# Will this change to a Trainium2 kernel pass its check?

The kernel runs 3 model parts in a row (internlm, longf, tinymoe) on the 8 cores of one Trainium2 chip. It is written with Tile and Bass and kept as a source tree under src/, which a build step joins into one file. The check builds it, runs it in the instruction-level simulator with the race detector on, and compares the outputs with a reference. The source before the change passes.

## The change

~~~diff
--- a/src/longf/handover.py
+++ b/src/longf/handover.py
@@ -1,6 +1,6 @@
 from src.common.exchange import send_all
 from src.common.routes import order, rank
-from src.internlm.config import tile_of
+from src.internlm.config import UNITS, tile_of
 from src.longf.config import HALO, LOCAL_TILE, LOCAL_TOKEN, MATES, X_IN, X_OUT
 def tile(k, arm, j):
     g, t, s, me = k.nc.gpsimd, k.t, k.s, rank(arm)
@@ -20,6 +20,8 @@
         g.wait_ge(getattr(s, f"x2r{l}"), X_IN)
     l, lo = divmod(LOCAL_TOKEN[me], 128)
     g.tensor_copy(t.lown, t.lx[:, l, :, lo : lo + 64]).then_inc(s.xl, 1)
+def mix_out_sp(k, _):
+    k.nc.sync.wait_ge(k.s.me, UNITS)
 def part_out_sp(k, _):
     k.nc.sync.wait_ge(k.s.pc, 2)
 def halo_out_sp(k, _):
--- a/src/order/attention.py
+++ b/src/order/attention.py
@@ -85,17 +85,16 @@
     heads.pe(k, 4)
     attend.mix_pe(k, 6)
     attend.mix_pe(k, 7)
-    output.next_pe(k, 2, 3, [(s.ve, 4), (s.rp, 4)])
     attend.scores_pe(k, 8)
-    attend.scores_pe(k, 9, [(s.pc, 1)])
-    k.nc.tensor.wait_ge(s.ex, 9)
-    warm.pe(k, 2, 0)
+    attend.scores_pe(k, 9)
+    output.next_pe(k, 2, 0, [(s.ex, 9)])
     attend.turn_pe(k, 8)
     attend.turn_pe(k, 9)
     output.add_pe(k, 0, 5)
     output.add_pe(k, 1, 6)
     attend.mix_pe(k, 8)
     attend.mix_pe(k, 9)
+    k.nc.tensor.wait_ge(s.pc, 1)
     warm.pe(k, 4, 0)
     lproject.pe(k, 0, 0, (s.yb0, 2))
     lproject.pe(k, 1, 1, (s.ex, 10))
@@ -112,9 +111,9 @@
     heads.pe(k, 4)
     attend.mix_pe(k, 6)
     attend.mix_pe(k, 7)
-    output.next_pe(k, 0, 5, [(s.pc, 1)])
     attend.scores_pe(k, 8)
     attend.scores_pe(k, 9)
+    output.next_pe(k, 0, 5, [(s.pc, 1)])
     k.nc.tensor.wait_ge(s.ex, 9)
     warm.pe(k, 2, 0)
     attend.turn_pe(k, 8)
@@ -219,10 +218,10 @@
 def first_dve(k):
     attend.mixed_dve(k, 6)
     attend.mixed_dve(k, 7)
-    output.part_dve(k, 0, 3)
     attend.max_dve(k, 8)
     attend.max_dve(k, 9)
     attend.weigh(k, 8)
+    output.part_dve(k, 0, 0)
     attend.weigh(k, 9)
     output.next_dve(k, 0, 5)
     output.next_dve(k, 1, 6)
--- a/src/order/experts.py
+++ b/src/order/experts.py
@@ -3,7 +3,7 @@
 from src.longf import finish
 from src.tinymoe import down, enter, experts, plan, reduce
 def sp(k):
-    k.stream.window = 4
+    k.stream.window = plan.LONG
     plan.load_pieces(k, 9, 15)
 def pe(k):
     enter.spread_pe(k)
--- a/src/order/longf.py
+++ b/src/order/longf.py
@@ -5,15 +5,15 @@
 from src.tinymoe import gates
 from src.tinymoe import plan as mplan
 def sp(k):
-    k.stream.window = 2
     small = plan.small(k) + mplan.small(k)
     for c in range(12):
         plan.load_rows(k, *(("wo2", c, c + 1) if c < 6 else ("wu", c - 6, c - 5)))
         for part in small[c : c + 1] if c < 11 else small[c:]:
             k.stream.start(*part)
+    mix, part, halo, x = handover.mix_out_sp, handover.part_out_sp, handover.halo_out_sp, handover.out_sp
     mplan.run(k, *(
-        [(1, 0, 2), handover.part_out_sp, "full", (1, 2, 6), ("wd", 0, 6)],
-        [(1, 0, 1), handover.halo_out_sp, "full", (1, 1, 5), handover.out_sp, (1, 5, 6), ("wd", 0, 6), (2, 0, 2)],
+        [(1, 0, 4), mix, (1, 4, 6), ("wd", 0, 2), part, ("wd", 2, 6), (2, 0, 4)],
+        [(1, 0, 4), halo, (1, 4, 6), ("wd", 0, 2), x, ("wd", 2, 6), (2, 0, 5)],
     ))
 def pe(k):
     fill = [(b, lo, lo + 4) for b in range(4) for lo in (0, 4)]
--- a/src/order/mlp.py
+++ b/src/order/mlp.py
@@ -10,8 +10,8 @@
 def sp(k):
     mix, rows, part = scatter.out_sp, mlp.out_sp, parts.out_sp
     mplan.run(k, *(
-        [mix, "full", (2, 0, 6), rows, (3, 0, 6), (4, 0, 6), part, (5, 0, 5), enter.sent_sp, (5, 5, 6), (6, 0, 6), (7, 0, 6), (8, 0, 6)],
-        [mix, "full", (2, 2, 6), (3, 0, 2), rows, (3, 2, 6), (4, 0, 6), (5, 0, 3), part, (5, 3, 6), (6, 0, 6), (7, 0, 6), (8, 0, 6)],
+        [mix, (2, 4, 6), (3, 0, 5), rows, (3, 5, 6), (4, 0, 6), (5, 0, 6), part, "long", (6, 0, 3), (7, 0, 1), enter.sent_sp, (7, 1, 3), (8, 0, 4)],
+        [mix, (2, 5, 6), (3, 0, 6), rows, (4, 0, 6), (5, 0, 6), "long", (6, 0, 1), part, (6, 1, 3), (7, 0, 3), (8, 0, 4)],
     ))
 def pe(k):
     output.begin_pe(k)
--- a/src/tinymoe/plan.py
+++ b/src/tinymoe/plan.py
@@ -1,6 +1,6 @@
 from src.common.arena import LAST, R1, R2, R4, SLOTS
 from src.common.routes import IDS, rank
-from src.common.stream import RING, SHORT
+from src.common.stream import SHORT
 from src.common.types import BF, F32
 from src.internlm.config import MATES, MIX_OUT, PART_OUT, TILES, UNITS
 from src.internlm.norm import there
@@ -18,7 +18,7 @@
 LOCAL = "gp gq rq xs hp hw hr hs mg mu sl sb hd dw yy pd pa sm su".split()
 REMOTE = [*(f"x5r{r}" for r in range(3)), "x6r0", "x6r1", "x7r"]
 SENT = ["x5s", "x6s", "x7s"]
-EARLY = 9
+EARLY, LONG = 6, 4
 def room(k, j):
     s = k.s
     if j >= len(SLOTS):
@@ -60,10 +60,8 @@
     for arm in k.nc.sync.switch_core_id(n=IDS):
         k.stream.window = window
         for step in halves[rank(arm) // MATES]:
-            if step == "full":
-                k.stream.window = RING
-            elif step == "slow":
-                k.stream.window = 2
+            if step == "long":
+                k.stream.window = LONG
             elif isinstance(step, tuple):
                 (load_parts if isinstance(step[0], int) else load_rows)(k, *step)
             else:
~~~

## Review

The diff replaces the "full" and "slow" window steps of src/tinymoe/plan.py with "long" and sets EARLY, LONG = 6, 4 where EARLY was 9. This read follows that hunk: what does EARLY bound, how does room(k, j) guard a weight slot before it is overwritten, and what does run do with each step?

~~~text
$ cat -n src/tinymoe/plan.py | sed -n '1,80p'
1	from src.common.arena import LAST, R1, R2, R4, SLOTS
2	from src.common.routes import IDS, rank
3	from src.common.stream import RING, SHORT
4	from src.common.types import BF, F32
5	from src.internlm.config import MATES, MIX_OUT, PART_OUT, TILES, UNITS
6	from src.internlm.norm import there
7	from src.longf.config import X_OUT
8	from src.longf.plan import load_rows
9	from src.tinymoe.config import CHUNKS, PIECES
10	PLACES = {
11	    "h": (R1 + 41600, (128, 3, 12, 32), BF), "y2": (R2 + 28288, (96, 1536), BF), "part": (R2 + 3712, (128, 12, 96), BF),
12	    "sg": (R2 + 19072, (128, 2, 4, 96), F32), "hid3": (R2 + 12928, (128, 2, 4, 96), BF),
13	    "got": (R4, (128, 8, 96), BF), "goth": (R4 + 1536, (64, 8, 96), BF), "gm": (R4 + 6400, (128, 12), BF), "gt": (R4 + 6432, (96, 5), BF),
14	    "gtf": (R4 + 6464, (96, 5), F32), "gb": (R4 + 6496, (128, 5, 96), F32), "xn": (R4 + 8416, (128, 384), BF), "hown": (R4 + 9184, (64, 12, 32), BF), "hx": (R2 + 32128, (64, 3, 12, 32), BF),
15	    "tb": (R4 + 9952, (96, 192), BF), "onesf": (LAST, (64, 64), F32), "pickr": (LAST + 256, (64, 32), F32), "picked": (LAST + 384, (64, 12, 32), BF), "diag": (R2 + 19072, (96, 5, 96), BF),
16	    **{f"piece{j}": (SLOTS[j % len(SLOTS)], (128, 4, 1536) if kind == "down" else (128, 12, 512), BF) for j, (kind, _) in enumerate(PIECES)},
17	}
18	LOCAL = "gp gq rq xs hp hw hr hs mg mu sl sb hd dw yy pd pa sm su".split()
19	REMOTE = [*(f"x5r{r}" for r in range(3)), "x6r0", "x6r1", "x7r"]
20	SENT = ["x5s", "x6s", "x7s"]
21	EARLY = 9
22	def room(k, j):
23	    s = k.s
24	    if j >= len(SLOTS):
25	        return [(s.mg, 1), (s.mu, 1), (s.mg, 2)][j - len(SLOTS) : j - len(SLOTS) + 1]
26	    zone_a = [(s.tx, 2 * TILES), (s.sq, there(TILES - 1)), (s.acc, TILES)]
27	    units = [(s.pv, UNITS)]
28	    sends = [(s.nt, 2), (s.x1s, MIX_OUT), (s.x1ps, PART_OUT), (s.x2s, X_OUT)]
29	    return [[(s.tx, 6), (s.sq, 9)], [], zone_a, zone_a, units, units, [(s.lo, 1)], [(s.oo, 3)], [(s.oo, 3)], [(s.up, 3)], [(s.dn, 2), (s.yp, 2)], sends][j]
30	def small(k):
31	    parts = [(k.t.gt, k.ins["tinymoe_gates"][:]), (k.t.gm, k.ins["tinymoe_g_m"].rearrange("(p c) -> p c", c=CHUNKS))]
32	    return [(*k.stream.book(name, 1), *part) for name, part in zip(("gates", "gm"), parts)]
33	def parts_of(k, j):
34	    kind, e = PIECES[j]
35	    dst, src = getattr(k.t, f"piece{j}"), k.ins["tinymoe_w_" + kind][e]
36	    if kind == "down":
37	        src, step = src.rearrange("(f p) n -> p f n", p=128), 1
38	    else:
39	        src, step = src.rearrange("(p c) n -> p c n", c=CHUNKS), 2 if j < EARLY else 4
40	    return [(dst[:, c : c + step], src[:, c : c + step]) for c in range(0, dst.shape[1], step)]
41	def load_parts(k, j, lo, hi):
42	    name, parts = f"piece{j}", parts_of(k, j)
43	    if lo == 0:
44	        for sem, value in room(k, j):
45	            k.nc.sync.wait_ge(sem, value)
46	        if name not in k.stream.numbers:
47	            k.stream.book(name, len(parts))
48	    for n, part in list(zip(k.stream.numbers[name], parts))[lo:hi]:
49	        k.stream.start(n, *part, SHORT if j < EARLY else None)
50	def load_pieces(k, lo, hi):
51	    for j in range(lo, hi):
52	        load_parts(k, j, 0, CHUNKS)
53	def run(k, *halves):
54	    for j in dict.fromkeys(j for half in halves for j, *_ in (step for step in half if isinstance(step, tuple))):
55	        if isinstance(j, int) and f"piece{j}" not in k.stream.numbers:
56	            k.stream.book(f"piece{j}", len(parts_of(k, j)))
57	        elif not isinstance(j, int) and j not in k.stream.numbers:
58	            k.stream.book(j, 6)
59	    window = k.stream.window
60	    for arm in k.nc.sync.switch_core_id(n=IDS):
61	        k.stream.window = window
62	        for step in halves[rank(arm) // MATES]:
63	            if step == "full":
64	                k.stream.window = RING
65	            elif step == "slow":
66	                k.stream.window = 2
67	            elif isinstance(step, tuple):
68	                (load_parts if isinstance(step[0], int) else load_rows)(k, *step)
69	            else:
70	                step(k, rank(arm))
~~~

EARLY halves the step of gate and up pieces (lines 39, 49): at j below EARLY six parts and SHORT, else three parts and None. room is waited only when lo == 0, and run books numbers before its arms. From the import of RING and SHORT in plan.py line 3: how do book, start and window in src/common/stream.py use the numbers, and which semaphore does a reader wait on?

~~~text
$ cat -n src/common/stream.py | sed -n '1,70p'
1	from math import prod
2	RING, SHORT, BIG = 16, 1024, 2**15
3	class Stream:
4	    def __init__(self, nc, tc):
5	        self.nc, self.ring = nc, [tc.alloc_semaphore(f"ring{n}") for n in range(RING)]
6	        self.numbers, self.next, self.window, self.big = {}, 0, RING, set()
7	    def book(self, name, count):
8	        assert name not in self.numbers, name
9	        self.numbers[name] = range(self.next, self.next + count)
10	        self.next += count
11	        return self.numbers[name]
12	    def start(self, n, dst, src, cut=None):
13	        if n >= RING:
14	            self.there(self.nc.sync, n - RING)
15	        if prod(dst.shape) >= BIG:
16	            earlier = sorted(m for m in self.big if m < n)
17	            if self.window < RING and len(earlier) >= self.window:
18	                self.there(self.nc.sync, earlier[-self.window])
19	            self.big.add(n)
20	        self.nc.sync.dma_start(dst, src, max_dma_last_dim=cut).then_inc(self.ring[n % RING], 16)
21	    def load(self, name, *parts, cut=None):
22	        for n, (dst, src) in zip(self.book(name, len(parts)), parts):
23	            self.start(n, dst, src, cut)
24	    def wait(self, engine, *names):
25	        for name in names:
26	            for part in range(len(self.numbers[name])):
27	                self.wait_part(engine, name, part)
28	    def wait_part(self, engine, name, part):
29	        self.there(engine, self.numbers[name][part])
30	    def there(self, engine, n):
31	        engine.wait_ge(self.ring[n % RING], 16 * (n // RING + 1))
~~~

Stream shows that number n waits for n - 16 on its ring semaphore (lines 13-14, 31) and that, at a window below RING, a big transfer waits for the big one that lies window back, once there are that many (lines 15-18). Part counts hang on the kind of each piece, imported in plan.py line 9 from src/tinymoe/config.py. Which pieces are gate, up or down, and how many parts do pieces 1 to 14 then have?

~~~text
$ cat -n src/tinymoe/config.py | sed -n '1,40p'
1	WIDTH, FEATURES, TOKENS = 1536, 512, 96
2	EXPERTS = 5
3	CHUNKS = 12
4	BLOCKS = 4
5	SOURCES, ROWS = 3, 32
6	HALF = 384
7	SLICE = 192
8	GROUPS = (3, 2, 1, 0)
9	ROWS_IN, ROWS_OUT = 2, 8 * 2
10	SUM_IN, SUM_OUT = 4 * 4, 8 * 4
11	PIECES = [("gate", 0), ("up", 0), ("gate", 1), ("up", 1), ("down", 0), ("gate", 2), ("up", 2), ("down", 1),
12	          ("gate", 3), ("up", 3), ("down", 2), ("gate", 4), ("up", 4), ("down", 3), ("down", 4)]
~~~

The list makes 7 a down piece (down, expert 1), so config.py lines 11-12 and plan.py lines 36-40 give piece7 four parts, while the changed mlp.py lists give (7, 0, 1), (7, 1, 3) and (7, 0, 3), without part 3. Does any other line of src/ start stream parts or set its window, and which lines of src/ wait for parts?

~~~text
$ grep -rnE 'load_parts|load_pieces|plan\.run|def run|stream\.(window|start|book|wait|load|there)|EARLY|wait_part|piece|PIECES' src
src/tinymoe/gates.py:6:    k.stream.wait(dve, "gates")
src/tinymoe/down.py:1:from src.tinymoe.config import BLOCKS, EXPERTS, GROUPS, PIECES, TOKENS
src/tinymoe/down.py:8:    pe, t, s, j = k.nc.tensor, k.t, k.s, PIECES.index(("down", e))
src/tinymoe/down.py:21:            k.stream.wait_part(pe, f"piece{j}", f)
src/tinymoe/down.py:24:                w = getattr(t, f"piece{j}")[:, f, 128 * b : 128 * b + 128]
src/tinymoe/experts.py:2:from src.tinymoe.config import BLOCKS, CHUNKS, PIECES, SOURCES, TOKENS
src/tinymoe/experts.py:7:    pe, t, s, j = k.nc.tensor, k.t, k.s, PIECES.index((kind, e))
src/tinymoe/experts.py:13:    w, acc = getattr(t, f"piece{j}"), rows(k, kind, e)
src/tinymoe/experts.py:14:    parts = len(k.stream.numbers[f"piece{j}"])
src/tinymoe/experts.py:16:        k.stream.wait_part(pe, f"piece{j}", n)
src/tinymoe/config.py:11:PIECES = [("gate", 0), ("up", 0), ("gate", 1), ("up", 1), ("down", 0), ("gate", 2), ("up", 2), ("down", 1),
src/tinymoe/plan.py:9:from src.tinymoe.config import CHUNKS, PIECES
src/tinymoe/plan.py:16:    **{f"piece{j}": (SLOTS[j % len(SLOTS)], (128, 4, 1536) if kind == "down" else (128, 12, 512), BF) for j, (kind, _) in enumerate(PIECES)},
src/tinymoe/plan.py:21:EARLY = 9
src/tinymoe/plan.py:32:    return [(*k.stream.book(name, 1), *part) for name, part in zip(("gates", "gm"), parts)]
src/tinymoe/plan.py:34:    kind, e = PIECES[j]
src/tinymoe/plan.py:35:    dst, src = getattr(k.t, f"piece{j}"), k.ins["tinymoe_w_" + kind][e]
src/tinymoe/plan.py:39:        src, step = src.rearrange("(p c) n -> p c n", c=CHUNKS), 2 if j < EARLY else 4
src/tinymoe/plan.py:41:def load_parts(k, j, lo, hi):
src/tinymoe/plan.py:42:    name, parts = f"piece{j}", parts_of(k, j)
src/tinymoe/plan.py:47:            k.stream.book(name, len(parts))
src/tinymoe/plan.py:49:        k.stream.start(n, *part, SHORT if j < EARLY else None)
src/tinymoe/plan.py:50:def load_pieces(k, lo, hi):
src/tinymoe/plan.py:52:        load_parts(k, j, 0, CHUNKS)
src/tinymoe/plan.py:53:def run(k, *halves):
src/tinymoe/plan.py:55:        if isinstance(j, int) and f"piece{j}" not in k.stream.numbers:
src/tinymoe/plan.py:56:            k.stream.book(f"piece{j}", len(parts_of(k, j)))
src/tinymoe/plan.py:58:            k.stream.book(j, 6)
src/tinymoe/plan.py:59:    window = k.stream.window
src/tinymoe/plan.py:61:        k.stream.window = window
src/tinymoe/plan.py:64:                k.stream.window = RING
src/tinymoe/plan.py:66:                k.stream.window = 2
src/tinymoe/plan.py:68:                (load_parts if isinstance(step[0], int) else load_rows)(k, *step)
src/tinymoe/enter.py:63:    k.stream.wait(dve, "gm")
src/internlm/turn.py:7:    k.stream.wait(pe, f"x{i}")
src/internlm/turn.py:18:        k.stream.wait(dve, "gain")
src/internlm/norm.py:13:    k.stream.wait(a, f"x{i}")
src/internlm/norm.py:21:        k.stream.wait(a, f"x{LAST}")
src/internlm/project.py:15:                k.stream.wait_part(pe, w, c // 8)
src/internlm/project.py:24:        k.stream.wait(dve, "turn")
(75 lines in all)
~~~

The shown part of the list holds load_pieces and load_parts as the loaders of pieces, and down.py line 21 waits for a part f of a down piece; 75 lines in all, so it is cut at 40. Does src/tinymoe/down.py wait for and read every f of piece7, part 3 included, and in what order, by the loop around line 21?

~~~text
$ cat -n src/tinymoe/down.py | sed -n '1,45p'
1	from src.tinymoe.config import BLOCKS, EXPERTS, GROUPS, PIECES, TOKENS
2	BANK = (0, 1, 2, 7)
3	def group(k, g):
4	    return k.bank[BANK[g]][:, 0 : 3 * TOKENS]
5	def block(k, b):
6	    return group(k, b // 3)[:, TOKENS * (b % 3) : TOKENS * (b % 3) + TOKENS]
7	def pe(k, e):
8	    pe, t, s, j = k.nc.tensor, k.t, k.s, PIECES.index(("down", e))
9	    if e == 0:
10	        pe.wait_ge(s.dc, 2)
11	        pe.wait_ge(s.dd, 2)
12	        for b in range(3 * len(GROUPS)):
13	            h, lo = b % 6 // 3, 128 * (b % 3)
14	            pe.matmul(block(k, b), t.y1b[:, lo : lo + 128], t.place[:, TOKENS * h : TOKENS * h + TOKENS], start=b % 3 == 0, stop=False, skip_group_check=True)
15	    pe.wait_ge(s.hd, e + 1)
16	    ends = e == EXPERTS - 1
17	    steps = [((f,), range(3 * len(GROUPS))) for f in range(BLOCKS // 2 if ends else BLOCKS)]
18	    steps += [((2, 3), range(3 * g, 3 * g + 3)) for g in (GROUPS if ends else ())]
19	    for fs, blocks in steps:
20	        for f in fs:
21	            k.stream.wait_part(pe, f"piece{j}", f)
22	        for b in blocks:
23	            for f in fs:
24	                w = getattr(t, f"piece{j}")[:, f, 128 * b : 128 * b + 128]
25	                last = pe.matmul(block(k, b), w, t.hid3[:, e % 2, f], start=False, stop=ends and f == BLOCKS - 1, skip_group_check=True)
26	        if ends and len(fs) == 2:
27	            last.then_inc(s.yy, 1)
28	    if not ends:
29	        last.then_inc(s.dw, 1)
~~~

The earlier list was cut at 40 of 75 lines, so the order files were not shown. Which lines under src/order start pieces, run the plan lists or set the window, and does any of them besides the two changed lists load a part of piece 7?

~~~text
$ grep -rnE 'load_parts|load_pieces|plan\.run|\(7, |stream\.(window|start|load|book)|\.sp\(' src/order
src/order/experts.py:6:    k.stream.window = 4
src/order/experts.py:7:    plan.load_pieces(k, 9, 15)
src/order/longf.py:8:    k.stream.window = 2
src/order/longf.py:13:            k.stream.start(*part)
src/order/longf.py:14:    mplan.run(k, *(
src/order/mlp.py:12:    mplan.run(k, *(
src/order/mlp.py:13:        [mix, "full", (2, 0, 6), rows, (3, 0, 6), (4, 0, 6), part, (5, 0, 5), enter.sent_sp, (5, 5, 6), (6, 0, 6), (7, 0, 6), (8, 0, 6)],
src/order/mlp.py:14:        [mix, "full", (2, 2, 6), (3, 0, 2), rows, (3, 2, 6), (4, 0, 6), (5, 0, 3), part, (5, 3, 6), (6, 0, 6), (7, 0, 6), (8, 0, 6)],
src/order/attention.py:21:        mplan.load_parts(k, 0, n, n + 1)
src/order/attention.py:23:            k.stream.start(*part)
~~~

down.py lines 17-21 wait for each f below BLOCKS = 4 of piece7, part 3 included, and under src/order the lists in mlp.py stand as the loaders of piece 7. To see whether another increment could meet that wait: where in src/ are the ring semaphores, load_rows or stream starts used outside src/order, src/tinymoe and src/internlm?

~~~text
$ grep -rnE '\.ring|ring\[|stream\.(start|load|there)|load_rows|load_parts|load_pieces|sem_clear|semaphore_clear|\.clear\(' src
src/tinymoe/plan.py:8:from src.longf.plan import load_rows
src/tinymoe/plan.py:41:def load_parts(k, j, lo, hi):
src/tinymoe/plan.py:49:        k.stream.start(n, *part, SHORT if j < EARLY else None)
src/tinymoe/plan.py:50:def load_pieces(k, lo, hi):
src/tinymoe/plan.py:52:        load_parts(k, j, 0, CHUNKS)
src/tinymoe/plan.py:68:                (load_parts if isinstance(step[0], int) else load_rows)(k, *step)
src/main.py:19:    k.t.used.clear()
src/internlm/plan.py:25:    t, ins, load = k.t, k.ins, k.stream.load
src/internlm/plan.py:33:            k.stream.start(numbers[w][h], *half(getattr(t, w), "w_" + w[1], h))
src/internlm/plan.py:42:        k.stream.load(f"x{i}", rows_of_x(k, i))
src/internlm/plan.py:56:            k.stream.start(j, *part)
src/common/stream.py:5:        self.nc, self.ring = nc, [tc.alloc_semaphore(f"ring{n}") for n in range(RING)]
src/common/stream.py:20:        self.nc.sync.dma_start(dst, src, max_dma_last_dim=cut).then_inc(self.ring[n % RING], 16)
src/common/stream.py:31:        engine.wait_ge(self.ring[n % RING], 16 * (n // RING + 1))
src/order/experts.py:7:    plan.load_pieces(k, 9, 15)
src/order/longf.py:11:        plan.load_rows(k, *(("wo2", c, c + 1) if c < 6 else ("wu", c - 6, c - 5)))
src/order/longf.py:13:            k.stream.start(*part)
src/order/attention.py:21:        mplan.load_parts(k, 0, n, n + 1)
src/order/attention.py:23:            k.stream.start(*part)
src/longf/plan.py:30:    k.stream.load("biases", *((k.t.rows[64:65, at : at + hi - lo], row(n, lo, hi)) for at, n, lo, hi in parts))
src/longf/plan.py:38:def load_rows(k, name, lo=0, hi=6):
src/longf/plan.py:44:        k.stream.start(k.stream.numbers[name][c], dst[:, c], src[:, c], SHORT)
~~~

The complete list shows one increment of a ring semaphore, stream.py line 20, and start lines outside src/tinymoe that name other tiles or run before piece 7, so piece7 part 3 stays unloaded. One open hazard is banks: the hunks in src/order/attention.py turn next_pe(k, 2, 3) into bank argument 0. Which lines define next_pe, next_dve, part_dve and add_pe, and what else uses bank 0?

~~~text
$ grep -rnE '(next_pe|next_dve|part_dve|add_pe|add_dve|begin_pe)\(|bank\[(0|3|5|c|b|d|bank|j)\]|warm\.pe\(|def (scores|turn|mix|heads|max|weigh|mixed)\w*\(' src
src/tinymoe/reduce.py:21:    pe, t, y = k.nc.tensor, k.t, k.bank[5][0:TOKENS, 0:SLICE]
src/tinymoe/reduce.py:31:    k.nc.vector.tensor_copy(k.t.tb, k.bank[5][0:TOKENS, 0:SLICE]).then_inc(k.s.su, 1)
src/tinymoe/reduce.py:32:    k.nc.vector.tensor_copy(k.t.y2[:, 0:SLICE], k.bank[5][0:TOKENS, 0:SLICE]).then_inc(k.s.su, 1)
src/internlm/output.py:7:def next_pe(k, slot, bank, free):
src/internlm/output.py:13:        out = k.bank[bank][:, 128 * b : 128 * b + 128]
src/internlm/output.py:19:def add_pe(k, j, bank):
src/internlm/output.py:22:    k.nc.tensor.matmul(k.bank[bank][:, 0:256], k.t.ident, part, start=False, stop=True, skip_group_check=True).then_inc(k.s.ob, 1)
src/internlm/output.py:23:def part_dve(k, j, bank):
src/internlm/output.py:25:    k.nc.vector.tensor_copy(k.t.pf[:, j, 0:2].rearrange("p b t -> p (b t)"), k.bank[bank][:, 0:256]).then_inc(k.s.pc, 1)
src/internlm/output.py:26:def next_dve(k, j, bank):
src/internlm/output.py:28:    k.nc.vector.tensor_copy(k.t.yT[:, j, 0:2].rearrange("p b t -> p (b t)"), k.bank[bank][:, 0:256]).then_inc(k.s.yb0, 1)
src/internlm/output.py:42:def rest_begin_pe(k, own):
src/internlm/attend.py:6:        return i, g, 128, k.bank[0][:, 128 * g : 128 * g + 128], k.bank16[4]
src/internlm/attend.py:14:def scores_pe(k, u, more=()):
src/internlm/attend.py:25:def max_dve(k, u):
src/internlm/attend.py:31:def weigh(k, u):
src/internlm/attend.py:33:def turn_pe(k, u):
src/internlm/attend.py:36:def turned_act(k, u):
src/internlm/attend.py:38:def mix_pe(k, u):
src/internlm/attend.py:42:def mixed_dve(k, u):
src/internlm/heads.py:4:def turned(k, i):
src/common/warm.py:5:        k.nc.tensor.matmul(k.bank[bank], k.t.ones, rows, start=True, stop=True)
src/common/warm.py:9:        k.nc.tensor.matmul(k.bank[bank], k.t.ident, rows, start=True, stop=True)
src/common/softmax.py:9:def weighed(k, engine, u):
src/common/softmax.py:11:def scores_pe(k, u, s, parts, masks, free):
src/common/softmax.py:19:def max_dve(k, u, s, n):
src/common/softmax.py:31:def weigh(k, u, n):
src/common/softmax.py:39:def turn_pe(k, u, n, bank, free):
src/common/softmax.py:47:def turned(k, u, n, bank, engine):
src/common/softmax.py:53:def mix_pe(k, u, mix, values, free):
src/common/softmax.py:60:def mixed(k, u, mix, dst, engine):
src/order/experts.py:10:    warm.pe(k, 2, 1)
src/order/experts.py:17:    warm.pe(k, 7, 3)
src/order/mlp.py:17:    output.begin_pe(k)
src/order/mlp.py:18:    first.rest_begin_pe(k, False)
src/order/mlp.py:24:    first.rest_begin_pe(k, True)
src/order/mlp.py:29:    warm.pe(k, 4, 5)
src/order/mlp.py:33:    warm.pe(k, 4, 5)
src/order/mlp.py:39:        parts.begin_pe(k)
src/order/mlp.py:40:        warm.pe(k, 3, 5)
(86 lines in all)
~~~

The list gives next_pe(k, slot, bank, free) at output.py line 7 and part_dve's read of k.bank[bank] at line 25; attend.py line 6 also uses bank 0. From the hunk at line 85 of src/order/attention.py: what writes and waits around next_pe, scores_pe for units 8 and 9, turn_pe and mix_pe?

~~~text
$ cat -n src/order/attention.py | sed -n '70,130p'
70	    attend.turn_pe(k, 5)
71	    attend.mix_pe(k, 4)
72	    project.pe(k, 4, 7, 8)
73	    attend.mix_pe(k, 5)
74	    attend.scores_pe(k, 6)
75	    attend.scores_pe(k, 7)
76	    project.pe(k, 4, 8, 16)
77	    by_half(k, k.nc.tensor, first_pe, second_pe)
78	def first_pe(k):
79	    s = k.s
80	    k.stream.wait(k.nc.tensor, "xo", "wo")
81	    output.next_pe(k, 0, 5, [(s.ex, 5)])
82	    attend.turn_pe(k, 6)
83	    output.next_pe(k, 1, 6, [(s.ex, 6)])
84	    attend.turn_pe(k, 7)
85	    heads.pe(k, 4)
86	    attend.mix_pe(k, 6)
87	    attend.mix_pe(k, 7)
88	    output.next_pe(k, 2, 3, [(s.ve, 4), (s.rp, 4)])
89	    attend.scores_pe(k, 8)
90	    attend.scores_pe(k, 9, [(s.pc, 1)])
91	    k.nc.tensor.wait_ge(s.ex, 9)
92	    warm.pe(k, 2, 0)
93	    attend.turn_pe(k, 8)
94	    attend.turn_pe(k, 9)
95	    output.add_pe(k, 0, 5)
96	    output.add_pe(k, 1, 6)
97	    attend.mix_pe(k, 8)
98	    attend.mix_pe(k, 9)
99	    warm.pe(k, 4, 0)
100	    lproject.pe(k, 0, 0, (s.yb0, 2))
101	    lproject.pe(k, 1, 1, (s.ex, 10))
102	    output.next_pe(k, 3, 1, [(s.te, 10)])
103	    for u in (10, 11, 12):
104	        lattend.scores_pe(k, u)
105	def second_pe(k):
106	    s = k.s
107	    k.stream.wait(k.nc.tensor, "xo", "wo")
108	    output.next_pe(k, 2, 5, [(s.ex, 5)])
109	    attend.turn_pe(k, 6)
110	    output.next_pe(k, 3, 6, [(s.ex, 6)])
111	    attend.turn_pe(k, 7)
112	    heads.pe(k, 4)
113	    attend.mix_pe(k, 6)
114	    attend.mix_pe(k, 7)
115	    output.next_pe(k, 0, 5, [(s.pc, 1)])
116	    attend.scores_pe(k, 8)
117	    attend.scores_pe(k, 9)
118	    k.nc.tensor.wait_ge(s.ex, 9)
119	    warm.pe(k, 2, 0)
120	    attend.turn_pe(k, 8)
121	    attend.turn_pe(k, 9)
122	    attend.mix_pe(k, 8)
123	    attend.mix_pe(k, 9)
124	    output.add_pe(k, 0, 5)
125	    warm.pe(k, 6, 0)
126	    lproject.pe(k, 0, 1, (s.yb0, 1))
127	    output.next_pe(k, 1, 1, [(s.te, 10)])
128	    warm.pe(k, 12, 0)
129	    output.add_pe(k, 1, 1)
130	    warm.pe(k, 10, 0)
~~~

The call order on PE rests on what scores_pe, turn_pe and mix_pe use. From the attend.py lines 6 to 42 listed before: which banks do units 8 and 9 use for scores, turned weights and mix, and which semaphores do scores_pe, turn_pe and mix_pe wait for before they write a bank?

~~~text
$ cat -n src/internlm/attend.py | sed -n '1,50p'
1	from src.common import softmax
2	from src.internlm.config import GROUP, ORDER, TILES
3	def where(k, u):
4	    i, g = ORDER[u // GROUP], u % GROUP
5	    if i == 0:
6	        return i, g, 128, k.bank[0][:, 128 * g : 128 * g + 128], k.bank16[4]
7	    if i < TILES - 1:
8	        return i, g, 128 * (i + 1), k.bank[5 + g], k.bank16[4]
9	    two = k.every[:, 0:2] if g == 0 else k.every[:, 2:4]
10	    return i, g, 640, two.rearrange("p b n -> p (b n)"), k.bank16[1 if g else 4]
11	def both(engine, u, sem):
12	    if ORDER[u // GROUP] == 0:
13	        engine.wait_ge(sem, (u | 1) + 1)
14	def scores_pe(k, u, more=()):
15	    i, g, n, s, _ = where(k, u)
16	    free = [*more] if g else [(k.s.ke, i + 1)]
17	    if i == 0:
18	        free += [(k.s.xe, 2 * TILES)]
19	    elif i < TILES - 1:
20	        free += [(k.s.ex, u - 1)] if u >= GROUP else []
21	    else:
22	        free += [(k.s.ve, TILES)] if g else [(k.s.ex, u)]
23	    q, keys = k.t.qkT[:, g, 128 * i : 128 * i + 128], k.t.qkT[:, 2]
24	    softmax.scores_pe(k, u, s, [(q, keys[:, lo : min(lo + 512, n)], lo) for lo in range(0, n, 512)], [(k.t.causal, n - 128)], free)
25	def max_dve(k, u):
26	    both(k.nc.vector, u, k.s.sc)
27	    softmax.max_dve(k, u, where(k, u)[3], where(k, u)[2])
28	def exp_act(k, u):
29	    both(k.nc.scalar, u, k.s.mx)
30	    softmax.exp_act(k, u, where(k, u)[3], where(k, u)[2])
31	def weigh(k, u):
32	    softmax.weigh(k, u, where(k, u)[2])
33	def turn_pe(k, u):
34	    free = [(k.s.ex, 9)] if u == 9 else [(k.s.te, u), (k.s.ke, min(u // GROUP + 2, 4))]
35	    softmax.turn_pe(k, u, where(k, u)[2], where(k, u)[4], free)
36	def turned_act(k, u):
37	    softmax.turned(k, u, where(k, u)[2], where(k, u)[4], k.nc.scalar)
38	def mix_pe(k, u):
39	    i = ORDER[u // GROUP]
40	    free = [(k.s.ve, i + 1), *([(k.s.me, u)] if u else [])]
41	    softmax.mix_pe(k, u, k.bank[7][:, 0:128], [k.t.v[:, j] for j in range(i + 1)], free)
42	def mixed_dve(k, u):
43	    i, g = ORDER[u // GROUP], u % GROUP
44	    softmax.mixed(k, u, k.bank[7][:, 0:128], k.t.mine[:, i, 128 * g : 128 * g + 128], k.nc.vector)
~~~

The output.py side of the bank hazard is named by the list at lines 7 to 28. Which waits does next_pe make before its first matmul into the bank, and which semaphores order part_dve, which the diff moves behind weigh(k, 8), with the bank's writer and with later writers?

~~~text
$ cat -n src/internlm/output.py | sed -n '1,45p'
1	from src.common.matmul import accumulate
2	from src.common.types import ALU
3	from src.internlm.config import BLOCKS, FIRST, HEAD_CHUNKS, MIX_IN, OWN, PART_IN, TILE0, UNITS, block
4	def chunks(k, slot, b, tokens=slice(0, 128)):
5	    t = k.t
6	    return [(block(t.wo[:, c], b), t.mixT[:, slot, c // 2, c % 2, tokens]) for c in range(HEAD_CHUNKS)]
7	def next_pe(k, slot, bank, free):
8	    pe, t, s, own = k.nc.tensor, k.t, k.s, slot < OWN
9	    for sem, value in free:
10	        pe.wait_ge(sem, value)
11	    pe.wait_ge(getattr(s, f"x1t{slot}"), MIX_IN)
12	    for b in range(2):
13	        out = k.bank[bank][:, 128 * b : 128 * b + 128]
14	        if own:
15	            pe.matmul(out, block(t.xo[:, slot], b), t.ident, start=b == 0, stop=False, skip_group_check=True)
16	        last = accumulate(pe, out, chunks(k, slot, b), new=b == 0 and not own, done=not own)
17	    if not own:
18	        last.then_inc(s.pp, 1)
19	def add_pe(k, j, bank):
20	    k.nc.tensor.wait_ge(getattr(k.s, f"x1p{j}"), PART_IN)
21	    part = k.t.pr[:, j, 0:2].rearrange("p b t -> p (b t)")
22	    k.nc.tensor.matmul(k.bank[bank][:, 0:256], k.t.ident, part, start=False, stop=True, skip_group_check=True).then_inc(k.s.ob, 1)
23	def part_dve(k, j, bank):
24	    k.nc.vector.wait_ge(k.s.pp, j + 1)
25	    k.nc.vector.tensor_copy(k.t.pf[:, j, 0:2].rearrange("p b t -> p (b t)"), k.bank[bank][:, 0:256]).then_inc(k.s.pc, 1)
26	def next_dve(k, j, bank):
27	    k.nc.vector.wait_ge(k.s.ob, j + 1)
28	    k.nc.vector.tensor_copy(k.t.yT[:, j, 0:2].rearrange("p b t -> p (b t)"), k.bank[bank][:, 0:256]).then_inc(k.s.yb0, 1)
29	def first_pe(k, b, lo, hi):
30	    pe, t, s, y = k.nc.tensor, k.t, k.s, k.bank[1].rearrange("p (b t) -> p b t", b=BLOCKS)
31	    if b == lo == 0:
32	        pe.wait_ge(getattr(s, f"x1t{TILE0}"), MIX_IN)
33	        for sem, value in ((s.te, UNITS), (s.pc, 2), (s.yb0, 2)):
34	            pe.wait_ge(sem, value)
35	    accumulate(pe, y[:, b], chunks(k, TILE0, b)[lo:hi], new=b == lo == 0, done=False)
36	    if hi == HEAD_CHUNKS:
37	        last = pe.matmul(y[:, b, 0:FIRST], block(t.xo0, b), t.ident[0:FIRST, 0:FIRST], start=False, stop=b == BLOCKS - 1, skip_group_check=True)
38	        if b == BLOCKS - 1:
39	            last.then_inc(s.oo, 1)
40	def rest_block(k, b):
41	    return k.bank[1][:, 256 * (b - 2) : 256 * (b - 1)]
42	def rest_begin_pe(k, own):
43	    pe, t, s = k.nc.tensor, k.t, k.s
44	    pe.wait_ge(s.ys, 2 if own else 1)
45	    for b in (2, 3) if own else ():
~~~

attend.py line 9 puts unit 8's scores in banks 0 and 1 and unit 9's in 2 and 3; next_pe into bank 0 now waits ex 9. Dropping (s.rp, 4) from the free list of next_pe and (s.pc, 1) from that of scores 9 leaves the free list of scores 9 with ve alone, at attend.py line 22. From those names: who increments rp, ke and ve, and who else waits for pc or me?

~~~text
$ grep -rnE 's\.(rp|ke|ve|pc|me)\b|TILES =|TILES,|UNITS' src/internlm
src/internlm/norm.py:4:from src.internlm.config import TILES, WIDTH
src/internlm/config.py:2:TILES = 5
src/internlm/config.py:6:UNITS = TILES * GROUP
src/internlm/output.py:3:from src.internlm.config import BLOCKS, FIRST, HEAD_CHUNKS, MIX_IN, OWN, PART_IN, TILE0, UNITS, block
src/internlm/output.py:25:    k.nc.vector.tensor_copy(k.t.pf[:, j, 0:2].rearrange("p b t -> p (b t)"), k.bank[bank][:, 0:256]).then_inc(k.s.pc, 1)
src/internlm/output.py:33:        for sem, value in ((s.te, UNITS), (s.pc, 2), (s.yb0, 2)):
src/internlm/project.py:9:        pe.wait_ge(k.s.rp, i - 1)
src/internlm/project.py:10:        pe.wait_ge(k.s.ve, i - 1)
src/internlm/project.py:34:    last.then_inc(k.s.rp, 1)
src/internlm/project.py:38:    engine.wait_ge(k.s.rp, i + 1)
src/internlm/project.py:44:    a.wait_ge(k.s.rp, i + 1)
src/internlm/project.py:45:    a.activation(t.v[:, i], k.bank[2 + i % 2][:, 384:512], ACT.Copy, scale=t.rms[:, i : i + 1]).then_inc(k.s.ve, 1)
src/internlm/plan.py:4:from src.internlm.config import CHUNKS, FIRST, HEAD_CHUNKS, MATES, OWN, TILES, columns_of, tile_of
src/internlm/attend.py:16:    free = [*more] if g else [(k.s.ke, i + 1)]
src/internlm/attend.py:22:        free += [(k.s.ve, TILES)] if g else [(k.s.ex, u)]
src/internlm/attend.py:34:    free = [(k.s.ex, 9)] if u == 9 else [(k.s.te, u), (k.s.ke, min(u // GROUP + 2, 4))]
src/internlm/attend.py:40:    free = [(k.s.ve, i + 1), *([(k.s.me, u)] if u else [])]
src/internlm/deliver.py:4:from src.longf.config import FIRST_UNIT, UNITS, X_OUT
src/internlm/deliver.py:9:    pe.wait_ge(s.te, FIRST_UNIT + UNITS)
src/internlm/deliver.py:10:    pe.wait_ge(s.me, FIRST_UNIT + UNITS)
src/internlm/heads.py:13:        pe.wait_ge(k.s.ke, i)
src/internlm/heads.py:23:    a.copy(t.qkT[:, 2, 128 * i : 128 * i + 128], rows[:, 2]).then_inc(k.s.ke, 1)
src/internlm/gather.py:6:    g.wait_ge(s.me, GROUP * (ORDER.index(i) + 1))
src/internlm/gather.py:17:    k.nc.gpsimd.wait_ge(k.s.pc, j + 1)
~~~

project.py line 44 waits for rp 5 before line 45 raises ve to 5, so scores 9 keep the rope order through attend.py line 22. The lines for softmax.weigh were not opened, so the order of part_dve behind it stays open. The decisive hazard is piece7, whose part 3 no loader starts. Does the changed kernel stop on the wait for that part?

## Verdict

1. The change sets EARLY to 6 and rewrites the piece lists. In config.py lines 11-12 index 7 is down, expert 1; plan.py lines 36-40 give it four parts. Index 8 is a gate and now has three.
2. Before, (7, 0, 6) loaded all four. Now one half has (7, 0, 1) and (7, 1, 3), the other (7, 0, 3): parts 0, 1, 2. The spare bound of (8, 0, 4) adds nothing. experts.py line 7 resumes at piece 9.
3. plan.py line 56 still books four numbers. down.py lines 17-21 make PE wait for part 3, since BLOCKS is 4. Only stream.py line 20 increments that ring semaphore.
4. No later transfer can meet the wait: number n + 16 first waits for n (stream.py lines 13-14). Pieces 8 to 12 book 3 + 3 + 4 + 3 + 3 = 16 numbers behind part 3, so the last part of piece 12 is n + 16, and sync blocks there. PE blocks in down for expert 1.
5. Banks: next_pe into bank 0 waits for ex 9, after unit 8's scores (attend.py line 9). Scores 9 in banks 2 and 3 wait for ve 5, which follows rp 5 (project.py lines 44-45). The later bank 0 warm waits for pc 1. softmax.weigh was not read; part_dve's order on the vector engine is open, and weighs little.
6. The missing part weighs most: a deadlock.

Forecast: deadlock.

## The check

~~~text
tile_stack_internlm_longf_tinymoe.py: 44 modules, 1878 lines
E   concourse.bass_interp.DeadlockException: Deadlock detected!
Core 2 deadlocked waiting for Sem216 (pd), sem=0 is_ge 1 in I-80540:  PL RemoteDMAHostgenTriggerAnt wait:S[pd]>=1 out=[dt.bfloat16@timed_kernel/got_178_set+12480:[[768, 4], [1, 96]], dt.bfloat16@timed_kernel/got_178_set+18624:[[768, 4], [1, 96]], dt.bfloat16@timed_kernel/got_178_set+24768:[[768, 4], [1, 96]], dt.bfloat16@timed_kernel/got_178_set+30912:[[768, 4], [1, 96]], dt.bfloat16@timed_kernel/got_178_set+37056:[[768, 4], [1, 96]], dt.bfloat16@timed_kernel/got_178_set+432
Core 2 deadlocked waiting for Sem209 (mg), sem=3 is_ge 4 in I-83736
Core 2 deadlocked waiting for Sem211 (sl), sem=3 is_ge 4 in I-83768
Core 2 deadlocked waiting for Sem111 (ring10), sem=96 is_ge 112 in I-83315
Core 2 deadlocked waiting for Sem111 (ring10), sem=96 is_ge 112 in I-79977
(cores stuck: [0, 1, 2, 3, 4, 5, 6, 7]; every core's waits and its program are in check.log)
1 failed
~~~

## Finding the cause

The run stopped with ring10 at 96 where two instructions need 112, which is 16 * (6 + 1), so the awaited number is 16 * 6 + 10 = 106 by stream.py line 31. From that message: which lines in check.log hold the two ring10 waits, on core 2 and on other cores?

~~~text
$ grep -rnE 'ring10|I-83315|I-79977' check.log
21: Core 2 deadlocked waiting for Sem111 (ring10), sem=96 is_ge 112 in instruction I-83315
22: Core 2 deadlocked waiting for Sem111 (ring10), sem=96 is_ge 112 in instruction I-79977
2337: I-3415:  PL EventSemaphore wait:S[ring10]>=32 wait:S[ring11]>=32  layer=timed_kernel
2369: I-3465:  PL EventSemaphore wait:S[ring10]>=32 wait:S[ring11]>=32  layer=timed_kernel
2401: I-3515:  PL EventSemaphore wait:S[ring10]>=32 wait:S[ring11]>=32  layer=timed_kernel
2433: I-3565:  PL EventSemaphore wait:S[ring10]>=32 wait:S[ring11]>=32  layer=timed_kernel
2464: I-3613:  PL EventSemaphore wait:S[ring10]>=32 wait:S[ring11]>=32  layer=timed_kernel
2496: I-3663:  PL EventSemaphore wait:S[ring10]>=32 wait:S[ring11]>=32  layer=timed_kernel
2529: I-3763:  PL EventSemaphore wait:S[ring10]>=32 wait:S[ring11]>=32  layer=timed_kernel
2561: I-3813:  PL EventSemaphore wait:S[ring10]>=32 wait:S[ring11]>=32  layer=timed_kernel
2593: I-3863:  PL EventSemaphore wait:S[ring10]>=32 wait:S[ring11]>=32  layer=timed_kernel
2625: I-3913:  PL EventSemaphore wait:S[ring10]>=32 wait:S[ring11]>=32  layer=timed_kernel
2657: I-3963:  PL EventSemaphore wait:S[ring10]>=32 wait:S[ring11]>=32  layer=timed_kernel
2690: I-4015:  PL EventSemaphore wait:S[ring10]>=32 wait:S[ring11]>=32  layer=timed_kernel
2722: I-4065:  PL EventSemaphore wait:S[ring10]>=32 wait:S[ring11]>=32  layer=timed_kernel
2748: Core 1 deadlocked waiting for Sem111 (ring10), sem=96 is_ge 112 in instruction I-79977
2751: Core 1 deadlocked waiting for Sem111 (ring10), sem=96 is_ge 112 in instruction I-83315
3176: I-4115:  PL EventSemaphore wait:S[ring10]>=32 wait:S[ring11]>=32  layer=timed_kernel
3944: I-4165:  PL EventSemaphore wait:S[ring10]>=32 wait:S[ring11]>=32  layer=timed_kernel
4432: I-4215:  PL EventSemaphore wait:S[ring10]>=32 wait:S[ring11]>=32  layer=timed_kernel
5168: I-4265:  PL EventSemaphore wait:S[ring10]>=32 wait:S[ring11]>=32  layer=timed_kernel
5175: I-3415:  PL EventSemaphore wait:S[ring10]>=32 wait:S[ring11]>=32  layer=timed_kernel
5232: I-4315:  PL EventSemaphore wait:S[ring10]>=32 wait:S[ring11]>=32  layer=timed_kernel
5239: I-3465:  PL EventSemaphore wait:S[ring10]>=32 wait:S[ring11]>=32  layer=timed_kernel
5296: I-4365:  PL EventSemaphore wait:S[ring10]>=32 wait:S[ring11]>=32  layer=timed_kernel
5303: I-3515:  PL EventSemaphore wait:S[ring10]>=32 wait:S[ring11]>=32  layer=timed_kernel
5358: I-4413:  PL EventSemaphore wait:S[ring10]>=32 wait:S[ring11]>=32  layer=timed_kernel
5365: I-3565:  PL EventSemaphore wait:S[ring10]>=32 wait:S[ring11]>=32  layer=timed_kernel
5421: I-4463:  PL EventSemaphore wait:S[ring10]>=32 wait:S[ring11]>=32  layer=timed_kernel
5428: I-3613:  PL EventSemaphore wait:S[ring10]>=32 wait:S[ring11]>=32  layer=timed_kernel
5486: I-4513:  PL EventSemaphore wait:S[ring10]>=32 wait:S[ring11]>=32  layer=timed_kernel
5493: I-3713:  PL EventSemaphore wait:S[ring10]>=32 wait:S[ring11]>=32  layer=timed_kernel
[cut]
~~~

The shown lines of check.log give two ring10 waits, I-83315 and I-79977, on cores 1 and 2, at 96 of 112; their engines and source lines were not shown. The same number 106 is awaited twice, which agrees with one reader and one later transfer. Does loading piece7 part 3 in both halves of src/order/mlp.py cure it?

The message names ring10 at 96 where two instructions need 112 = 16 * (6 + 1), so number 106 = 16 * 6 + 10 was never completed. It is likely piece7 part 3. piece7 is a down piece (config.py lines 11-12) with four parts (plan.py lines 36-40), and plan.py line 56 books four numbers. Changed lines 13 and 14 of src/order/mlp.py load (7, 0, 1), (7, 1, 3) and (7, 0, 3), so part 3 is not started in either half. The two waits are likely PE at down.py line 21 and sync at stream.py line 14, before the transfer 16 numbers later, the last part of piece 12. The waits for mg 4, sl 4 and pd 1 likely follow from those two. The lists seem to have taken the part counts of pieces 7 and 8 the wrong way round: 8 has three parts.

~~~diff
--- a/src/order/mlp.py
+++ b/src/order/mlp.py
@@ -10,8 +10,8 @@
 def sp(k):
     mix, rows, part = scatter.out_sp, mlp.out_sp, parts.out_sp
     mplan.run(k, *(
-        [mix, (2, 4, 6), (3, 0, 5), rows, (3, 5, 6), (4, 0, 6), (5, 0, 6), part, "long", (6, 0, 3), (7, 0, 1), enter.sent_sp, (7, 1, 3), (8, 0, 4)],
-        [mix, (2, 5, 6), (3, 0, 6), rows, (4, 0, 6), (5, 0, 6), "long", (6, 0, 1), part, (6, 1, 3), (7, 0, 3), (8, 0, 4)],
+        [mix, (2, 4, 6), (3, 0, 5), rows, (3, 5, 6), (4, 0, 6), (5, 0, 6), part, "long", (6, 0, 3), (7, 0, 1), enter.sent_sp, (7, 1, 4), (8, 0, 3)],
+        [mix, (2, 5, 6), (3, 0, 6), rows, (4, 0, 6), (5, 0, 6), "long", (6, 0, 1), part, (6, 1, 3), (7, 0, 4), (8, 0, 3)],
     ))
 def pe(k):
     output.begin_pe(k)
~~~

The ring10 wait should be met, the SP stream should run on through piece 14 and the kernel likely passes. What could still fail is the bank 0 order of part_dve against weigh(k, 8), which was not read to the end, but no line that was read points to a race there.

~~~text
tile_stack_internlm_longf_tinymoe.py: 44 modules, 1878 lines
Relative error of output 0 in the simulator: 3.482e-03
Relative error of output 1 in the simulator: 5.737e-03
Relative error of output 2 in the simulator: 6.971e-03
1 passed
~~~

## Why

In src/order/mlp.py the changed lists load piece7 as (7, 0, 1) and (7, 1, 3) in one half and as (7, 0, 3) in the other. piece7 is a down piece with four parts, and plan.py books four numbers, so part 3 is booked but not started. down.py makes PE wait for that part, and by stream.py the transfer 16 numbers later waits for it too. The run deadlocked with ring10 at 96 where two instructions needed 112; the message does not name the piece. Ending the lists at (7, 1, 4) and (7, 0, 4) made the check pass; the same patch cut (8, 0, 4) to (8, 0, 3), which selects the same three parts of piece8.

The kernel failed where both halves left one booked part of piece7 unstarted, and held, before the change and after the repair, where each half started all four.

Read before the verdict: src/tinymoe/plan.py:1-80, src/common/stream.py:1-70, src/tinymoe/config.py:1-40, src/tinymoe/down.py:1-45, src/order/attention.py:70-130, src/internlm/attend.py:1-50, src/internlm/output.py:1-45.
